# Will this change to a Trainium2 kernel pass its check?

The kernel runs 3 model parts in a row (bitnet, griffin, tinyllama) on the 8 cores of one Trainium2 chip. It is written with Tile and Bass and kept as a source tree under src/, which a build step joins into one file. The check builds it, runs it in the instruction-level simulator with the race detector on, and compares the outputs with a reference. The source before the change passes.

## The change

~~~diff
--- a/src/bitnet/ffn.py
+++ b/src/bitnet/ffn.py
@@ -61,8 +61,7 @@
     for i in range(3):
         ex.gather(gathered[i][:], jobs[i].tiles[3][:])
     mine = jobs[3].tiles[3][:REST]
-    ex.gather(gathered[3][0:REST, 1:9, :], mine)
-    ex.gather(gathered[3][REST_AT:REST_ROWS, 0:8, :], mine)
+    ex.gather_all([(gathered[3][0:REST, 1:9, :], mine), (gathered[3][REST_AT:REST_ROWS, 0:8, :], mine)])
 def down(k, chunks, weights, x1, done):
     y = []
     def finish(i):
--- a/src/bitnet/layer.py
+++ b/src/bitnet/layer.py
@@ -20,7 +20,6 @@
     prepare(k)
     table = angles.load_angles(k)
     angles.double(k, table)
-    k.last_head = load_last_head(k)
     return x, gain, table, mask
 def turned_input(k, x, gain):
     k.sums = k.tile("b_ss")
@@ -39,26 +38,23 @@
     return tables, rope.finish(tables), qkv.turn_values(k, 0, vT, rstd)
 def attention(k, hT, rstd, table, mask):
     w, last, chunks = k.stream, [k.tile(f"b_{n}4T") for n in "kv"], [k.tile(f"b_mix{i}") for i in range(3)]
-    with exchange(k, last) as ex:
+    last_head, share = load_last_head(k), slice(0, 2 * qkv.KV_SHARE)
+    with exchange(k, [*last, *chunks], 4) as ex:
         tables, keys, values = pair_keys_values(k, hT, rstd, table)
-        rope0 = qkv.query(k, 0, hT, w["b_wq"])
-        share = qkv.project_all(k, "kv", hT, k.last_head, slice(0, 2 * qkv.KV_SHARE))
-        query0 = rope0.finish(tables, k.nc.vector)
+        half_tables, k.mask, half = angles.half_tables(k, tables), attend.half_mask(k, mask), k.tile("b_hT_half")
+        embed.take_half(k, half[:], hT)
+        query0 = qkv.query(k, 0, hT, w["b_wq"]).finish(tables, k.nc.vector)
+        rope1 = qkv.query(k, 1, hT, w["b_wq"])
+        rows0 = attend.Rows(k, 0, attend.scores(k, 0, query0, keys))
+        share = qkv.project_all(k, "kv", hT, last_head, share)
+        query1 = rope1.finish(tables)
         qkv.send_last_head(k, ex, share, last)
-    banks0 = attend.scores(k, 0, query0, keys)
-    half_tables, k.mask, half = angles.half_tables(k, tables), attend.half_mask(k, mask), k.tile("b_hT_half")
-    embed.take_half(k, half[:], hT)
-    rows0 = attend.Rows(k, 0, banks0).normalized()
-    with exchange(k, chunks) as ex:
-        rope1 = qkv.query(k, 1, hT, w["b_wq"])
-        query1 = rope1.finish(tables)
-        turned0 = attend.turn(k, 0, rows0)
+        turned0 = attend.turn(k, 0, rows0.normalized())
         rope2 = qkv.query(k, 2, half, w["b_wq"])
-        last_rope = qkv.Rope(k, 1, "b_kT1", last[0], in_psum=False)
         ex.gather(chunks[0][:], attend.mix(k, 0, turned0, values)[:])
         rows1 = attend.Rows(k, 1, attend.scores(k, 1, query1, keys))
         query2 = rope2.finish(half_tables)
-        last_keys = last_rope.finish(tables)
+        last_keys = qkv.Rope(k, 1, "b_kT1", last[0], in_psum=False).finish(tables)
         rows1 = rows1.normalized()
         banks2 = attend.scores(k, 2, query2, last_keys)
         turned1 = attend.turn(k, 1, rows1)
@@ -75,7 +71,7 @@
     hidden = [k.tile(f"b_hid{i}") for i in range(4)]
     ffn.clear_rests(k, hidden)
     keep_warm(k, 2.5)
-    with exchange(k, hidden, 5) as ex:
+    with exchange(k, hidden) as ex:
         rstd = Rstd(k, "b_n2", handover.rows, D, power=1)
         ffn.up(k, ex, hidden, handover.chunks, rstd, w["b_wg"], w["b_wu"], rest)
     w.window(IN_DOWN, hidden[1][:, 0, :])
--- a/src/bitnet/qkv.py
+++ b/src/bitnet/qkv.py
@@ -11,8 +11,7 @@
 def send_last_head(k, ex, ps, gathered):
     mine = k.tile("b_kv4_mine")
     evacuate(k, mine[:], ps, engine="act")
-    for i, out in enumerate(gathered):
-        ex.gather(out[:], mine[i * KV_SHARE : (i + 1) * KV_SHARE, :], GATHER_ROWS)
+    ex.gather_all([(out[:], mine[i * KV_SHARE : (i + 1) * KV_SHARE, :]) for i, out in enumerate(gathered)], GATHER_ROWS)
 def turn_values(k, i, vT, rstd):
     out, ps = k.tile(f"b_v{i}"), k.arena.half("vt")
     for t, (t0, n) in enumerate(TOKENS):
--- a/src/common/exchange.py
+++ b/src/common/exchange.py
@@ -12,11 +12,14 @@
     def _next(self):
         self.used += 1
         return self.cc.sems[self.used - 1]
-    def gather(self, dst, src, pattern=GATHER, **sizes):
-        sem = self._next()
-        inc = self.cc.remote_dma_broadcast_einops(dst, src, remote_sem=sem, repeat=pattern, sizes=sizes or None)
-        self.k.tc.add_to_no_dep_group(SENDS, self.cc.last_trigger.ins)
-        self.cc.wait_inc(sem, inc, acquire=[dst])
+    def gather(self, dst, src, pattern=GATHER):
+        self.gather_all([(dst, src)], pattern)
+    def gather_all(self, pairs, pattern=GATHER):
+        sem, inc = self._next(), 0
+        for dst, src in pairs:
+            inc += self.cc.remote_dma_broadcast_einops(dst, src, remote_sem=sem, repeat=pattern)
+            self.k.tc.add_to_no_dep_group(SENDS, self.cc.last_trigger.ins)
+        self.cc.wait_inc(sem, inc, acquire=[dst for dst, _ in pairs])
     def to_first(self, whole, pairs):
         sem, pool = self._next(), [mybir.EngineType.Pool]
         for arm in self.k.tc.SwitchCoreId(pool):
--- a/src/common/stream.py
+++ b/src/common/stream.py
@@ -37,7 +37,9 @@
             weight.step = weight.tiles[0].shape[1]
     def window(self, n, after=None, sent=None):
         if sent is not None:
-            self.k.nc.sync.dma_start(out=self.k.arena.made[sent][0:1, 0:8], in_=self.k.zeros[0:1, 0:8])
+            tile = self.k.arena.made[sent]
+            at = (slice(0, 1), *[0] * (len(tile.shape) - 2), slice(0, 8))
+            self.k.nc.sync.dma_start(out=tile[at], in_=self.k.zeros[0:1, 0:8])
         if after is not None:
             tile = self.k.tile(f"landed{n}")
             reads_gathered(self.k, self.k.nc.sync.dma_start(out=tile[:], in_=after[0:1, 0:8]))
--- a/src/griffin/layer.py
+++ b/src/griffin/layer.py
@@ -5,7 +5,7 @@
 from src.common.warm import keep_warm
 from src.griffin import branches, ffn, gates
 from src.griffin.config import D
-from src.windows import IN_GATES, IN_OUT, IN_PROJECT, IN_UP2
+from src.windows import IN_DOWN2, IN_GATES, IN_OUT, IN_PROJECT, IN_UP2
 def run(k, y0, handover, rates, conv, last_output, send_next):
     w, x = k.stream, [y0[i][:, 0:256] for i in range(2)]
     gathered = [k.tile(f"g_u{i}") for i in range(2)]
@@ -15,13 +15,12 @@
     with exchange(k, gathered) as ex:
         rstd = Rstd(k, "g_n1", handover.rows, D)
         own_u, side = branches.branches(k, ex, gathered, handover.chunks, rstd, w["g_wu"], w["g_wy"], conv)
-    with exchange(k, last_output.rest, stream="outputs") as ex:
-        last_output.send(ex)
     w.window(IN_GATES, gathered[0][:, 0, :])
     gates.load_table(k, 0, AF.Exp)
-    last_output.turn(0)
     z = [k.tile(f"g_z{i}") for i in range(2)]
-    with exchange(k, z) as ex:
+    with exchange(k, [*z, *last_output.rest]) as ex:
+        last_output.send(ex)
+        last_output.turn(0)
         gates.recurrence(k, ex, z, gathered, w["g_wr"], w["g_wi"], own_u, side, rates)
     w.window(IN_OUT, z[0][:, 0, :])
     last_output.turn(1)
@@ -35,11 +34,12 @@
     with exchange(k, hidden) as ex:
         started = ffn.start_up(k, handover.chunks, Rstd(k, "g_n2", handover.rows, D), w["g_wg"], w["g_wup"])
         ffn.finish_up(k, ex, hidden, handover.chunks, started, w["g_wup"])
-    w.window(IN_PROJECT, hidden[2][:, 0, :])
+    w.window(IN_DOWN2, hidden[1][:, 0, :])
     gathered = k.tile("t_x")
     keep_warm(k, 3.0)
     with exchange(k, [gathered]) as ex:
         y = ffn.down(k, hidden, w["g_wd"], x1)
         send_next(ex, gathered, y)
+    w.window(IN_PROJECT, sent="t_x_mine")
     return y, gathered
 
--- a/src/tinyllama/attend.py
+++ b/src/tinyllama/attend.py
@@ -68,11 +68,10 @@
             dst = out[g * HEAD : (g + 1) * HEAD, :, parity::2]
             evacuate(k, dst, src.rearrange("p a h -> p h a"))
     return out
-def attend(k, ex, gathered, roped, v, blocks, kT, weights, meanwhile):
+def attend(k, ex, gathered, roped, v, blocks, kT, weights):
     v_row = k.tile("t_v_row")
     k.stream.issue(v_row, [(v_row[:].rearrange("o b e -> o (b e)"), v[:])], [v])
     place_queries(k, roped, blocks, kT)
-    meanwhile()
     past = arrange(k, weights["t_vp_raw"], "t_vp")
     banks = [scores(k, t, blocks, kT) for t in range(2)]
     rows = [softmax(k, t, banks[t]) for t in range(2)]
--- a/src/tinyllama/layer.py
+++ b/src/tinyllama/layer.py
@@ -9,7 +9,8 @@
         arranged = lambda: cache.arrange(k, w["t_kp_raw"], "t_kp")
         roped, v, past = qkv.queries_key_value(k, x, w, tables, arranged)
         kT = cache.turn_keys(k, past)
-        attend.attend(k, ex, mixed, roped, v, blocks, kT, w, lambda: send_out(ex))
+        attend.attend(k, ex, mixed, roped, v, blocks, kT, w)
+        send_out(ex)
         store_outs()
         keep_warm(k, 3.5)
         wo.output_projection(k, ex, mixed, w["t_wo"], residual, every)
--- a/src/windows.py
+++ b/src/windows.py
@@ -1,4 +1,4 @@
-START, AFTER_MIX, IN_UP, IN_DOWN, IN_BRANCHES, IN_GATES, IN_OUT, IN_UP2, IN_PROJECT = range(9)
+START, AFTER_MIX, IN_UP, IN_DOWN, IN_BRANCHES, IN_GATES, IN_OUT, IN_UP2, IN_DOWN2, IN_PROJECT = range(10)
 WINDOWS = [
     ["b_wk", "b_wv", "b_wq", "b_wo", "b_wg"],
     ["b_wu:3"],
@@ -8,7 +8,8 @@
     ["g_wi:1", "g_wo", "g_wg:3"],
     ["g_wg:1", "g_wup:1"],
     ["g_wup:3", "g_wd"],
-    ["t_wk", "t_wv", "t_wq", "t_kp_raw", "t_vp_raw", "t_wo"],
+    ["t_wk", "t_wv", "t_wq:1"],
+    ["t_wq:1", "t_kp_raw", "t_vp_raw", "t_wo"],
 ]
-LANDED = range(IN_UP, len(WINDOWS))
+LANDED = range(IN_UP, IN_PROJECT)
 
~~~

## Review

The change merges gathers under one semaphore, moves weight windows and joins exchanges. Which files make up src/, so that the memory, semaphore and queue code can be located?

~~~text
$ wc -l src/*
    1 src/NAME
   37 src/banks.py
   28 src/bitnet/angles.py
   58 src/bitnet/attend.py
   22 src/bitnet/config.py
   64 src/bitnet/embed.py
   80 src/bitnet/ffn.py
  105 src/bitnet/layer.py
   75 src/bitnet/plan.py
   34 src/bitnet/qkv.py
   48 src/bitnet/result.py
   55 src/bitnet/weights.py
   35 src/bitnet/wo.py
  206 src/build.py
   43 src/common/arena.py
   14 src/common/base.py
   30 src/common/consts.py
   49 src/common/exchange.py
   20 src/common/gated.py
   27 src/common/handover.py
   26 src/common/kernel.py
   24 src/common/linear.py
   55 src/common/norms.py
    7 src/common/outputs.py
   12 src/common/rope.py
   30 src/common/section.py
    6 src/common/softmax.py
   68 src/common/stream.py
   16 src/common/transpose.py
   43 src/common/vectors.py
   11 src/common/warm.py
   55 src/griffin/branches.py
   10 src/griffin/config.py
   54 src/griffin/ffn.py
   53 src/griffin/gates.py
   44 src/griffin/layer.py
   46 src/griffin/plan.py
   17 src/griffin/result.py
   11 src/griffin/weights.py
   22 src/inputs.py
    5 src/main.py
   46 src/schedule.py
   15 src/tinyllama/angles.py
   81 src/tinyllama/attend.py
   25 src/tinyllama/cache.py
   13 src/tinyllama/config.py
   15 src/tinyllama/layer.py
   38 src/tinyllama/plan.py
   46 src/tinyllama/qkv.py
   17 src/tinyllama/weights.py
   26 src/tinyllama/wo.py
   13 src/windows.py
 1981 total
~~~

The listing gave 51 or so source files, with src/common/exchange.py at 49 lines holding the class that the change edits. How does the exchange pick its semaphores, how many does it reserve by default, and what does the third argument to exchange mean?

~~~text
$ cat -n src/common/exchange.py | sed -n '1,49p'
1	from contextlib import contextmanager
2	from concourse.replica_groups import get_cc_xor_peer_info
3	from concourse import mybir
4	from src.common.base import GROUP, RANKS
5	GATHER = "R p c -> S p R c"
6	GATHER_TOKENS = "R p t c -> S p t R c"
7	GATHER_ROWS = "R p c -> S (R p) c"
8	SENDS = "sends"
9	class Exchange:
10	    def __init__(self, k, cc):
11	        self.k, self.cc, self.used = k, cc, 0
12	    def _next(self):
13	        self.used += 1
14	        return self.cc.sems[self.used - 1]
15	    def gather(self, dst, src, pattern=GATHER, **sizes):
16	        sem = self._next()
17	        inc = self.cc.remote_dma_broadcast_einops(dst, src, remote_sem=sem, repeat=pattern, sizes=sizes or None)
18	        self.k.tc.add_to_no_dep_group(SENDS, self.cc.last_trigger.ins)
19	        self.cc.wait_inc(sem, inc, acquire=[dst])
20	    def to_first(self, whole, pairs):
21	        sem, pool = self._next(), [mybir.EngineType.Pool]
22	        for arm in self.k.tc.SwitchCoreId(pool):
23	            rank = arm.logical % RANKS
24	            if rank:
25	                to = get_cc_xor_peer_info(arm.logical, rank, node_id_4=arm.node_id_4)
26	                for slot, source in pairs:
27	                    self.cc.remote_dma(
28	                        slot(rank),
29	                        source,
30	                        remote_sem=sem,
31	                        pid=to.peer_pid,
32	                        routing_id=to.peer_routing_id,
33	                        dma_engine_mask=to.peer_dma_mask,
34	                    )
35	            else:
36	                self.cc.wait_entry_barrier(synchronizes=[whole])
37	                peers = (get_cc_xor_peer_info(arm.logical + r, r, node_id_4=arm.node_id_4) for r in range(1, RANKS))
38	                engines = sum(bin(peer.peer_dma_mask).count("1") for peer in peers)
39	                self.cc.wait_inc(sem, engines * len(pairs), acquire=[whole])
40	def reads_gathered(k, inst):
41	    k.tc.declare_no_dep(inst.ins, group=SENDS, reason="the arrivals cover the data")
42	    return inst
43	@contextmanager
44	def exchange(k, outs, gathers=None, stream=None):
45	    if stream is None:
46	        k.exchanges += 1
47	        stream = "ab"[k.exchanges % 2]
48	    with k.tc.collective(replica_groups=GROUP, shared_outs=[o[:] for o in outs], sems=gathers or len(outs), stream=stream) as cc:
49	        yield Exchange(k, cc)
~~~

Lines 12 to 14 hand out cc.sems in order, and line 48 reserves gathers or len(outs) of them; streams a and b alternate by k.exchanges, and the old outputs exchange did not count. Which gathers does the attention body of src/bitnet/layer.py issue, and in what order?

~~~text
$ cat -n src/bitnet/layer.py | sed -n '1,80p'
1	from src.bitnet import angles, attend, embed, ffn, qkv, wo
2	from src.bitnet.config import D, SCALE
3	from src.bitnet.weights import load_last_head
4	from src.common.base import OP
5	from src.common.consts import Consts
6	from src.common.exchange import exchange
7	from src.common.handover import HandOver
8	from src.common.kernel import Rank
9	from src.common.norms import Rstd
10	from src.common.warm import keep_warm, prepare
11	from src.windows import AFTER_MIX, IN_BRANCHES, IN_DOWN, IN_UP, START
12	def load(k, after_input):
13	    x, gain = embed.load_input(k)
14	    after_input()
15	    k.rank = Rank(k.nc.sync)
16	    k.stream.window(START)
17	    k.rank_dve = Rank(k.nc.vector)
18	    k.consts = Consts(k)
19	    mask = attend.make_mask(k)
20	    prepare(k)
21	    table = angles.load_angles(k)
22	    angles.double(k, table)
23	    k.last_head = load_last_head(k)
24	    return x, gain, table, mask
25	def turned_input(k, x, gain):
26	    k.sums = k.tile("b_ss")
27	    embed.squares(k, x, 0, "act")
28	    embed.squares(k, x, 1, "dve")
29	    hT = embed.turn_input(k, x, gain)
30	    embed.squares(k, x, 2, "act")
31	    return hT, embed.norm(k)
32	def pair_keys_values(k, hT, rstd, table):
33	    w, vT = k.stream, k.tile("b_vT")
34	    rope = qkv.Rope(k, 0, "b_kT0", qkv.project_all(k, "kv", hT, w["b_wk"]))
35	    k.nc.scalar.copy(vT[:], qkv.project_all(k, "kv", hT, w["b_wv"]))
36	    k.scaled_sign = k.tile("b_scaled_sign")
37	    k.nc.vector.tensor_scalar(k.scaled_sign[:], k.consts.sign[:], SCALE**0.5, None, op0=OP.mult)
38	    tables = angles.turn_angles(k, table, embed.spread_norm(k, rstd))
39	    return tables, rope.finish(tables), qkv.turn_values(k, 0, vT, rstd)
40	def attention(k, hT, rstd, table, mask):
41	    w, last, chunks = k.stream, [k.tile(f"b_{n}4T") for n in "kv"], [k.tile(f"b_mix{i}") for i in range(3)]
42	    with exchange(k, last) as ex:
43	        tables, keys, values = pair_keys_values(k, hT, rstd, table)
44	        rope0 = qkv.query(k, 0, hT, w["b_wq"])
45	        share = qkv.project_all(k, "kv", hT, k.last_head, slice(0, 2 * qkv.KV_SHARE))
46	        query0 = rope0.finish(tables, k.nc.vector)
47	        qkv.send_last_head(k, ex, share, last)
48	    banks0 = attend.scores(k, 0, query0, keys)
49	    half_tables, k.mask, half = angles.half_tables(k, tables), attend.half_mask(k, mask), k.tile("b_hT_half")
50	    embed.take_half(k, half[:], hT)
51	    rows0 = attend.Rows(k, 0, banks0).normalized()
52	    with exchange(k, chunks) as ex:
53	        rope1 = qkv.query(k, 1, hT, w["b_wq"])
54	        query1 = rope1.finish(tables)
55	        turned0 = attend.turn(k, 0, rows0)
56	        rope2 = qkv.query(k, 2, half, w["b_wq"])
57	        last_rope = qkv.Rope(k, 1, "b_kT1", last[0], in_psum=False)
58	        ex.gather(chunks[0][:], attend.mix(k, 0, turned0, values)[:])
59	        rows1 = attend.Rows(k, 1, attend.scores(k, 1, query1, keys))
60	        query2 = rope2.finish(half_tables)
61	        last_keys = last_rope.finish(tables)
62	        rows1 = rows1.normalized()
63	        banks2 = attend.scores(k, 2, query2, last_keys)
64	        turned1 = attend.turn(k, 1, rows1)
65	        rows2 = attend.Rows(k, 2, banks2)
66	        ex.gather(chunks[1][:], attend.mix(k, 1, turned1, values)[:])
67	        last_values = qkv.turn_values(k, 1, last[1], rstd)
68	        turned2 = attend.turn(k, 2, rows2.normalized())
69	        ex.gather(chunks[2][:].rearrange("p a (b t) -> p (a b) t", b=2), attend.mix(k, 2, turned2, last_values)[:])
70	    return chunks
71	def feed_forward(k, x1, handover, meanwhile):
72	    w = k.stream
73	    rest = ffn.rest_weights(k, w["b_wg"], w["b_wu"])
74	    meanwhile()
75	    hidden = [k.tile(f"b_hid{i}") for i in range(4)]
76	    ffn.clear_rests(k, hidden)
77	    keep_warm(k, 2.5)
78	    with exchange(k, hidden, 5) as ex:
79	        rstd = Rstd(k, "b_n2", handover.rows, D, power=1)
80	        ffn.up(k, ex, hidden, handover.chunks, rstd, w["b_wg"], w["b_wu"], rest)
~~~

Lines 58, 66 and 69 of src/bitnet/layer.py hold three mix gathers and line 47 the last head, so four semaphores suit the merged attention exchange. The hazards here are the placement of b_mix0 to b_mix2 under the longer exchange, and slot reuse. Where does src/bitnet/plan.py place its tiles?

~~~text
$ cat -n src/bitnet/plan.py | sed -n '1,75p'
1	from src.bitnet.config import HALF, KV_SHARE, OWN, OWN_HIDDEN, REST_ROWS, T, TILES
2	from src.common.base import BF, F32, P
3	from src.common.norms import rstd_plan
4	from src.common.stream import weight_plan
5	THREE = range(3)
6	WIDTH = (T, T, HALF)
7	ROWS = [
8	    *[(f"b_wg_{i}", [P, 4, OWN_HIDDEN], BF, 0, 4) for i in range(5)],
9	    *[(f"b_wu_{i}", [P, 4, OWN_HIDDEN], BF, 0, 4) for i in range(5)],
10	    *[(f"b_wr_{i}", [P, 4, REST_ROWS], BF, 3, 4) for i in range(5)],
11	    *[(f"b_wd_{i}", [P, 8, OWN], BF, 1, 5) for i in THREE],
12	    ("b_wd_3", [P, 4, OWN], BF, 1, 5),
13	]
14	PLAN = [
15	    *[(f"b_x{t}", [P, 2560], BF, 0, 0) for t in THREE],
16	    *[(f"b_junk{t}", [P, 2560], BF, 0, 0) for t in THREE],
17	    ("b_gain_bf", [P, TILES], BF, 0, 0),
18	    ("b_gain", [P, TILES], F32, 0, 0),
19	    ("b_xown", [P, 3, 256], BF, 0, 2),
20	    ("b_xshared", [P, 2, P], BF, 0, 2),
21	    ("b_ss", [P, 3], F32, 0, 0),
22	    ("b_rstd", [P, 3], F32, 0, 2),
23	    ("b_rspread", [P, T], F32, 0, 1),
24	    ("b_rdiag", [P, T], F32, 0, 1),
25	    ("b_angles", [P, 2, 3, P], BF, 0, 1),
26	    ("b_scaled_sign", [P, 1], F32, 0, 1),
27	    ("b_hT", [P, TILES, T], BF, 0, 2),
28	    ("b_hT_half", [P, TILES, HALF], BF, 1, 2),
29	    *[(f"b_{n}_all", [P, T], F32, 1, 2) for n in ("cos", "sin")],
30	    *[(f"b_{n}_half", [P, HALF], F32, 1, 2) for n in ("cos", "sin")],
31	    *[(f"b_w{n}_0", [P, TILES, P], BF, 0, 1) for n in "kv"],
32	    ("b_w4", [P, TILES, 2 * KV_SHARE], BF, 0, 2),
33	    *weight_plan("b_wq", TILES, OWN, 4, 0, 2),
34	    *weight_plan("b_wo", TILES, OWN, 4, 0, 3),
35	    *ROWS,
36	    *[(f"b_xT{i}", [P, WIDTH[i]], BF, 2, 3) for i in THREE],
37	    ("b_vT", [P, T], BF, 1, 1),
38	    ("b_kv4_mine", [2 * KV_SHARE, T], BF, 1, 3),
39	    *[(f"b_{n}4T", [P, T], BF, 1, 2) for n in "kv"],
40	    *[(f"b_v{i}", [P, 3, P], BF, 1, 2) for i in range(2)],
41	    ("b_mask", [P, 608], BF, 0, 2),
42	    ("b_mask_half", [P, 2, T], BF, 0, 2),
43	    *[(f"b_kT{i}", [P, T], BF, 1, 2) for i in range(2)],
44	    *[(f"b_qT{i}", [P, WIDTH[i]], BF, 1, 2) for i in THREE],
45	    *[(f"b_rope_{n}{i}", [P, T], F32, 1, 1 if i == 0 else 2) for n in ("sw", "a", "b") for i in range(5)],
46	    *[(f"b_p{i}_{t}", [P, T], BF, 2, 2) for i in THREE for t in THREE],
47	    *[(f"b_pT{i}", [P, 3, WIDTH[i]], BF, 2, 2) for i in THREE],
48	    *[(f"b_stat{i}", [P, 3, 3], F32, 2, 2) for i in THREE],
49	    *[(f"b_mix_mine{i}", [P, WIDTH[i]], BF, 2, 3) for i in THREE],
50	    *[(f"b_mix{i}", [P, 8, T], BF, 2, 3) for i in range(2)],
51	    ("b_mix2", [P, 4, T], BF, 2, 3),
52	    *[(f"b_mixh{i}", [P, 8, HALF], BF, 3, 3) for i in range(2)],
53	    ("b_mixh2", [P, 4, HALF], BF, 3, 3),
54	    *[(f"b_x1_{i}", [P, WIDTH[i]], F32, 3, 5) for i in THREE],
55	    *[(f"b_x1_mine{i}", [P, WIDTH[i]], BF, 3, 4) for i in THREE],
56	    *[(f"b_sq{i}", [P, WIDTH[i]], BF, 3, 3) for i in THREE],
57	    *[(f"b_x1g{i}", [P, 8, T], BF, 3, 4) for i in range(2)],
58	    ("b_x1g2", [P, 4, T], BF, 3, 4),
59	    ("b_row", [1, T], F32, 3, 4),
60	    ("b_rows", [8, T], F32, 3, 4),
61	    *rstd_plan("b_n2", T, 4, 4),
62	    *[(f"b_h_{n}{i}", [P, T], F32, 4, 4) for n in "abc" for i in range(4)],
63	    ("b_h_d3", [P, T], F32, 4, 4),
64	    *[(f"b_hid_mine{i}", [P, T], BF, 4, 5) for i in range(4)],
65	    *[(f"b_hid{i}", [P, 8, T], BF, 4, 5) for i in THREE],
66	    ("b_hid3", [P, 9, T], BF, 4, 5),
67	    *[(f"b_hidh{i}", [P, 8, HALF], BF, 5, 5) for i in THREE],
68	    ("b_hidh3", [P, 4, HALF], BF, 5, 5),
69	    *[(f"b_y{i}", [P, WIDTH[i]], BF, 5, 8) for i in THREE],
70	    ("b_y_tail", [64, 256], BF, 5, 8),
71	    ("b_y_half", [P, 2, P], BF, 5, 8),
72	    ("b_y_main", [P, 2, 2048], BF, 5, 13),
73	    ("b_y_tails", [64, 8, 256], BF, 5, 13),
74	    ("b_y_shared", [P, 8, 2, P], BF, 5, 13),
75	]
~~~

The tiles named in the change are made through k.tile and k.arena. What does src/common/arena.py do when two tiles share bytes?

~~~text
$ cat -n src/common/arena.py | sed -n '1,43p'
1	from src.common.base import BF, F32, P, size_of
2	LIMIT = 207 * 1024
3	BANK_BYTES = 2048
4	class Entry:
5	    def __init__(self, name, shape, dtype, born, dies):
6	        self.name, self.shape, self.dtype, self.born, self.dies = name, list(shape), dtype, born, dies
7	        size = size_of(dtype)
8	        for n in shape[1:]:
9	            size *= n
10	        self.size = -(-size // 32) * 32
11	        self.offset = None
12	def place(entries: list[Entry], limit: int = LIMIT) -> int:
13	    top, done = 0, []
14	    for e in sorted(entries, key=lambda e: (-e.size, e.born, e.name)):
15	        spot = 0
16	        for other in sorted((o for o in done if o.born <= e.dies and e.born <= o.dies), key=lambda o: o.offset):
17	            if other.offset - spot >= e.size:
18	                break
19	            spot = max(spot, other.offset + other.size)
20	        e.offset = spot
21	        done.append(e)
22	        top = max(top, spot + e.size)
23	    assert top <= limit, f"SBUF plan needs {top} bytes a partition, {limit} are there"
24	    return top
25	class Arena:
26	    def __init__(self, sbuf, psum, entries: list[tuple], banks: dict[str, tuple]):
27	        self.sbuf, self.psum, self.banks, self.uses, self.made = sbuf, psum, banks, {}, {}
28	        self.entries = {e[0]: Entry(*e) for e in entries}
29	        assert len(self.entries) == len(entries), "two entries of one name"
30	        self.top = place(list(self.entries.values()))
31	    def tile(self, name: str):
32	        e = self.entries.pop(name)
33	        self.made[name] = tile = self.sbuf.tile(e.shape, e.dtype, name=name, tag=name, offset=e.offset)
34	        return tile
35	    def bank(self, name: str, dtype=F32):
36	        n = self.uses[name] = self.uses.get(name, -1) + 1
37	        bank = self.banks[name][n % len(self.banks[name])]
38	        shape = [P, BANK_BYTES // size_of(dtype)]
39	        return self.psum.tile(shape, dtype, name=f"{name}_{n}", tag=f"{name}_{bank}", offset=bank * BANK_BYTES)
40	    def half(self, name: str):
41	        return self.bank(name, BF)
42	def usage(entries) -> list[int]:
43	    return [sum(e.size for e in entries if e.born <= s <= e.dies) for s in range(14)]
~~~

Plans give born and dies stages, the function place of src/common/arena.py packs by size, largest first, then born, and b_mix tiles are born at stage 2 though the joined exchange opens at stage 1. The hazard is that b_mix bytes are shared with tiles dying at stage 1. Which sizes set the offsets (T, TILES, OWN, HALF)?

~~~text
$ cat -n src/bitnet/config.py | sed -n '1,22p'
1	from src.common.base import token_tiles
2	T = 320
3	HALF = 160
4	D = 2560
5	TILES = 20
6	KV_HEADS = 5
7	KV_SHARE = 16
8	SCALE = 0.088388348
9	TOKENS = token_tiles(T)
10	HALF_TOKENS = token_tiles(HALF)
11	OWN = 384
12	OWN_HIDDEN = 432
13	REST = 48
14	REST_AT = 64
15	REST_ROWS = REST_AT + REST
16	TWO, SHARED = 256, 2048
17	def model_chunks(chunks, tokens=slice(None)):
18	    first = [[(2 * r + i, chunks[i][:, r, tokens]) for r in range(8)] for i in (0, 1)]
19	    return first + [[(16 + a, chunks[2][:, a, tokens]) for a in range(4)]]
20	def hidden_chunks(chunks):
21	    full = [[(8 * i + r, chunks[i][:, r, :]) for r in range(8)] for i in (0, 1, 2)]
22	    return full + [[(24 + a, chunks[3][:REST_ROWS, 2 * a + 1, :]) for a in range(4)]]
~~~

With T 320 and TILES 20, b_mix0 (stages 2 to 3) does not exclude b_rope_*0, b_vT, b_wk_0 or b_wv_0 (dying at 1), so their bytes may coincide. Which rope tiles does qkv.Rope take for its index in src/bitnet/qkv.py?

~~~text
$ cat -n src/bitnet/qkv.py | sed -n '1,34p'
1	from src.bitnet.config import KV_SHARE, T, TILES, TOKENS
2	from src.common.base import P
3	from src.common.exchange import GATHER_ROWS
4	from src.common.linear import project
5	from src.common.rope import rotate, swap
6	from src.common.transpose import evacuate, transpose
7	def project_all(k, use, hT, weights, columns=slice(0, P)):
8	    ps = k.arena.bank(use)[: columns.stop - columns.start, 0 : hT.shape[2]]
9	    project(k, ps, weights, columns, [(j, hT[:, j, :]) for j in range(TILES)])
10	    return ps
11	def send_last_head(k, ex, ps, gathered):
12	    mine = k.tile("b_kv4_mine")
13	    evacuate(k, mine[:], ps, engine="act")
14	    for i, out in enumerate(gathered):
15	        ex.gather(out[:], mine[i * KV_SHARE : (i + 1) * KV_SHARE, :], GATHER_ROWS)
16	def turn_values(k, i, vT, rstd):
17	    out, ps = k.tile(f"b_v{i}"), k.arena.half("vt")
18	    for t, (t0, n) in enumerate(TOKENS):
19	        transpose(k, ps[:n, t * P : (t + 1) * P], vT[:, t0 : t0 + n])
20	    for t, (t0, n) in enumerate(TOKENS):
21	        evacuate(k, out[:n, t, :], ps[:n, t * P : (t + 1) * P], rstd[:n, t : t + 1], engine=("dve", "act", "dve")[t])
22	    return out
23	def scratch(k, i, width=T):
24	    return [k.tile(f"b_rope_{n}{i}")[:, 0:width] for n in ("sw", "a", "b")]
25	class Rope:
26	    def __init__(self, k, n, name, heads, in_psum=True):
27	        self.k, self.name, self.heads, self.scratch = k, name, heads, scratch(k, n, heads.shape[1])
28	        swap(k, self.scratch[0], heads, in_psum)
29	    def finish(self, tables, engine=None):
30	        out = self.k.tile(self.name)
31	        rotate(self.k, out[:], self.heads, tables, self.scratch, engine or self.k.nc.gpsimd)
32	        return out
33	def query(k, i, hT, weights):
34	    return Rope(k, 2 + i, f"b_qT{i}", project_all(k, "q", hT, weights, slice(i * P, (i + 1) * P)))
~~~

Offsets worked from the plan: b_hT_half ends at 12800+6400=19200, so b_mix0 is 19200 to 24320. What do the pages in docs/ say of overlapping tiles, of tiles at an offset and of slots waiting on each other?

~~~text
$ grep -rnE 'overlap|offset=|release.*(slot|tile)|(slot|tile).*release|deadlock' docs
(library or docs, not printed)
~~~

The grep pointed to docs/trainium-docs/programming-models/02-tile.md lines 48 to 87, where a first write waits for the tiles written earlier on the same bytes. The hazard is that b_vT and b_rope_*0 are first written after the ready signal lists b_mix0. What happens there to an overlapping tile listed in shared_outs?

~~~text
$ cat -n docs/trainium-docs/programming-models/02-tile.md | sed -n '46,90p'
(library or docs, not printed)
~~~

How does the collective's opening in lib/concourse/tile.py use shared_outs and the barrier signal?

~~~text
$ grep -rnE 'shared_outs|release=|synchronizes=|barrier_signals' lib/concourse/tile.py
(library or docs, not printed)
~~~

The page says a first write waits for the last use of tiles written earlier on its bytes, and, under pool reuse, that the signal which permits other cores' writes into a tile must name that tile; the grep pointed to lib/concourse/tile.py lines 2429 to 2528 for it. What release does the ready signal carry?

~~~text
$ cat -n lib/concourse/tile.py | sed -n '2426,2505p'
(library or docs, not printed)
~~~

For a group that is not an HBM sibling pair, the first ready signal carries release=shared_aps at the opening, lines 2429 and 2487 of lib/concourse/tile.py; whether that is a first write was not shown. A first write under b_mix0 would wait for the last use of b_mix0, so where does src/bitnet/wo.py read the gathered chunks?

~~~text
$ cat -n src/bitnet/wo.py | sed -n '1,35p'
1	from src.bitnet.config import HALF, T, TWO, model_chunks
2	from src.bitnet.embed import take_half
3	from src.common.base import OP, P
4	from src.common.linear import Output
5	COLUMNS = (slice(0, TWO, 2), slice(1, TWO, 2), slice(TWO, TWO + P))
6	def own_outputs(k, weights, name):
7	    return [Output(k.arena.bank(name)[:, 0:width], weights, c) for c, width in zip(COLUMNS, (T, T, HALF))]
8	def project_own(k, outputs, chunks, halves, early, done):
9	    half = []
10	    for n in range(early):
11	        for out in outputs[:2]:
12	            out.add(k, chunks[n], False)
13	        half.append(halves(n))
14	        outputs[2].add(k, half[n], False)
15	    half += [halves(n) for n in range(early, len(chunks))]
16	    rest = [s for c in chunks[early:] for s in c]
17	    for i in (0, 1):
18	        outputs[i].add(k, rest, True)
19	        done(i)
20	    outputs[2].add(k, [s for h in half[early:] for s in h], True)
21	    done(2)
22	def output_projection(k, ex, handover, chunks, weights, xT):
23	    x1 = []
24	    def done(i):
25	        x1.append(k.tile(f"b_x1_{i}"))
26	        k.nc.vector.tensor_tensor(x1[i][:], outputs[i].view, xT[i][:], op=OP.add)
27	        handover.send(ex, i, x1[i][:], k.vectors("bitnet_g_m3") if i == 2 else k.vectors("bitnet_g_m", i), k.consts.ones[:])
28	    def halves(n):
29	        half = k.tile(f"b_mixh{n}")
30	        take_half(k, half[:], chunks[n])
31	        return [(tile, half[:, j, :]) for j, (tile, _) in enumerate(model_chunks(chunks)[n])]
32	    outputs = own_outputs(k, weights, "wo")
33	    project_own(k, outputs, model_chunks(chunks), halves, 2, done)
34	    handover.send_squares(ex)
35	    return x1
~~~

src/bitnet/wo.py line 30 reads chunks after attention; it was not shown outright that the ready signal is the first write of b_mix0. The other hazards were not all followed to their deciding lines. Does the build find the cycle over the bytes of b_mix0?

## Verdict

1. The change lists b_mix0 to b_mix2 in the exchange opened ahead of pair_keys_values; formerly they entered the second exchange (layer.py line 52), after the key rope.
2. In plan.py b_mix0 lives in stages 2 to 3, b_rope_*0 and b_vT in stage 1, so place in src/common/arena.py lets them share. b_hT ends at 12800 and b_hT_half at 12800+6400=19200. b_mix0 takes 19200 to 19200+5120=24320. The first b_rope_*0 tile, 320*4=1280 bytes, first fits at 19200 too.
3. For a group that is not an HBM sibling pair, the first ready signal names shared_outs in its release= at the opening. The Tile page makes a first write wait for the last use of tiles written earlier on its bytes.
4. The risk that weighs most: if the signal counts as the first write of b_mix0, which is likely but was not read outright, then qkv.py line 28, filling the key scratch, waits for b_mix0's last use, in wo.py line 30 or later. That read needs the gather of mix 0, hence the keys and that scratch: a cycle. Otherwise peers' writes would race with the rope.
5. Counts: the merged exchange has four gathers and four semaphores (exchange.py lines 12 to 14). The landed names remain 2 to 8.
6. Open: PSUM bank order, Griffin's joined exchange, the t_x_mine window and tinyllama's late send; each is judged less likely to fire.

Forecast: deadlock.

## The check

~~~text
tile_stack_bitnet_griffin_tinyllama.py: 50 modules, 1826 lines
E   concourse.bass_interp.DeadlockException: Deadlock detected!
E   Tile b_rope_sw0_411 (needed by I-414, InstTensorCopy from src/common/rope.py:4) is waiting for a slot of tag 'b_rope_sw0' (without tag= or offset=, a tile's tag is its name) of pool 'sbuf' (bufs=1); live tiles on the bytes of that tag's free slots: b_mix0_378.
E   If tiles on the same bytes must be live at the same time, give one of them other bytes, for example with offset= or a larger ring window.
Core 0 deadlocked waiting for tile slot b_rope_sw0_411 (space=SB, bytes=163840, tag=Some("b_rope_sw0_sbuf_95")) in I-414
(cores stuck: [0]; every core's waits and its program are in check.log)
1 failed
~~~

## Finding the cause

The check named b_rope_sw0 waiting for bytes held by b_mix0. A likely cure is b_mix born at stage 1. Which callers of gather exist, as the change dropped its sizes, and which uses of the exchange stand beside them?

~~~text
$ grep -rnE '\.gather(_all)?\(|to_first\(|exchange\(|\.rest\b' src
src/griffin/gates.py:53:        ex.gather(gathered[i][:], mine[:])
src/griffin/layer.py:15:    with exchange(k, gathered) as ex:
src/griffin/layer.py:21:    with exchange(k, [*z, *last_output.rest]) as ex:
src/griffin/layer.py:29:    with exchange(k, handover.outs) as ex:
src/griffin/layer.py:34:    with exchange(k, hidden) as ex:
src/griffin/layer.py:40:    with exchange(k, [gathered]) as ex:
src/griffin/result.py:14:    ex.to_first(out[:], [(lambda r: out[:, r], mine[:])])
src/griffin/ffn.py:47:        ex.gather(chunk[:], job.tiles[3][:])
src/griffin/branches.py:46:        ex.gather(gathered[i][:], mine[:])
src/common/handover.py:22:        ex.gather(chunk, send)
src/common/handover.py:27:        ex.gather(self.rows[:], self.row[:], GATHER_ROWS)
src/common/exchange.py:16:        self.gather_all([(dst, src)], pattern)
src/common/exchange.py:23:    def to_first(self, whole, pairs):
src/common/exchange.py:47:def exchange(k, outs, gathers=None, stream=None):
src/tinyllama/layer.py:8:    with exchange(k, [mixed, out, every]) as ex:
src/tinyllama/attend.py:80:    ex.gather(gathered[:], mine[:], "R p h b -> S p R h b")
src/tinyllama/wo.py:25:    ex.to_first(every[:], [(lambda r: every[:, r], y[:])])
src/tinyllama/qkv.py:11:    ex.gather(gathered[:], mine[:], "R p i b -> S p R i b")
src/bitnet/layer.py:42:    with exchange(k, [*last, *chunks], 4) as ex:
src/bitnet/layer.py:54:        ex.gather(chunks[0][:], attend.mix(k, 0, turned0, values)[:])
src/bitnet/layer.py:62:        ex.gather(chunks[1][:], attend.mix(k, 1, turned1, values)[:])
src/bitnet/layer.py:65:        ex.gather(chunks[2][:].rearrange("p a (b t) -> p (a b) t", b=2), attend.mix(k, 2, turned2, last_values)[:])
src/bitnet/layer.py:74:    with exchange(k, hidden) as ex:
src/bitnet/layer.py:79:    with exchange(k, handover.outs) as ex:
src/bitnet/layer.py:98:    with exchange(k, handover.outs) as ex:
src/bitnet/result.py:31:        self.rest = k.tile("b_y_tails"), k.tile("b_y_shared")
src/bitnet/result.py:35:        for out, source in zip(self.rest, self.mine):
src/bitnet/result.py:37:            ex.to_first(out[:], [(lambda r, out=out: out[:, r], source[:])])
src/bitnet/result.py:39:        return stores(self.k, self.main, *self.rest)
src/bitnet/ffn.py:62:        ex.gather(gathered[i][:], jobs[i].tiles[3][:])
src/bitnet/ffn.py:64:    ex.gather_all([(gathered[3][0:REST, 1:9, :], mine), (gathered[3][REST_AT:REST_ROWS, 0:8, :], mine)])
src/bitnet/qkv.py:14:    ex.gather_all([(out[:], mine[i * KV_SHARE : (i + 1) * KV_SHARE, :]) for i, out in enumerate(gathered)], GATHER_ROWS)
~~~

How many semaphores does last_output.send of src/bitnet/result.py take in the exchange with z?

~~~text
$ cat -n src/bitnet/result.py | sed -n '1,48p'
1	from src.bitnet.config import HALF_TOKENS, TWO
2	from src.common.base import P
3	from src.common.exchange import reads_gathered
4	from src.common.transpose import evacuate, transpose
5	FIRST = 256
6	def turn_rest(k, y):
7	    tail, half = k.tile("b_y_tail"), k.tile("b_y_half")
8	    k.nc.gpsimd.memset(half[:, 1, :], 0.0)
9	    ps = k.arena.half("y")
10	    for i in range(2):
11	        transpose(k, ps[:64, i * P : (i + 1) * P], y[i][:, FIRST:])
12	    evacuate(k, tail[:].rearrange("t (p i) -> t i p", i=2), ps[:64, 0:TWO].rearrange("t (i p) -> t i p", i=2))
13	    ps = k.arena.half("y")
14	    for t, (t0, n) in enumerate(HALF_TOKENS):
15	        transpose(k, ps[:n, t * P : (t + 1) * P], y[2][:, t0 : t0 + n])
16	        evacuate(k, half[:n, t, :], ps[:n, t * P : (t + 1) * P])
17	    return tail, half
18	def turn_main(k, chunks, main, t):
19	    for group in range(2):
20	        ps = k.arena.half("y")
21	        for r in range(4):
22	            for i, chunk in enumerate(chunks):
23	                at, source = (2 * r + i) * P, chunk[:, 4 * group + r, t * P : (t + 1) * P]
24	                reads_gathered(k, transpose(k, ps[:, at : at + P], source))
25	        out = main[:, t, group * 1024 : (group + 1) * 1024]
26	        evacuate(k, out.rearrange("t (r p i) -> t r i p", r=4, i=2), ps[:].rearrange("t (r i p) -> t r i p", r=4, i=2))
27	class Output:
28	    def __init__(self, k, y, chunks):
29	        self.k, self.chunks, self.main = k, chunks, k.tile("b_y_main")
30	        self.mine = turn_rest(k, y)
31	        self.rest = k.tile("b_y_tails"), k.tile("b_y_shared")
32	    def turn(self, t):
33	        turn_main(self.k, self.chunks, self.main, t)
34	    def send(self, ex):
35	        for out, source in zip(self.rest, self.mine):
36	            self.k.nc.gpsimd.tensor_copy(out[:, 0], source[:])
37	            ex.to_first(out[:], [(lambda r, out=out: out[:, r], source[:])])
38	    def stores(self):
39	        return stores(self.k, self.main, *self.rest)
40	def stores(k, main, tails, shared):
41	    out = k.outs[0]
42	    pairs = [(out[t * P : (t + 1) * P, 0:2048], main[:, t, :]) for t in range(2)]
43	    pairs.append((out[FIRST:, 0:2048], tails[:].rearrange("p r c -> p (r c)")))
44	    halves = out.rearrange("(b t) c -> b t c", b=2)[:, :, 2048:2560].rearrange("b t (a c) -> b t a c", a=4)
45	    for t, (t0, n) in enumerate(HALF_TOKENS):
46	        source = shared[:n, :, t, :].rearrange("p (a b) c -> p b a c", b=2)
47	        pairs += [(halves[b, t0 : t0 + n], source[:, b]) for b in range(2)]
48	    return pairs
~~~

Does check.log print further tiles or cycles beyond the pair b_rope_sw0 and b_mix0?

~~~text
$ grep -rnE 'waiting for a slot|live tiles|Deadlock|deadlocked|b_mix|b_vT|b_wk|blocked' check.log
2:Core 0, ins I-415, InstTensorCopy from src/common/rope.py:5 deadlocked waiting for instruction I-414, InstTensorCopy from src/common/rope.py:4 to start in instruction I-415
3:Core 0, ins I-437, InstTensorCopy from src/bitnet/layer.py:34 deadlocked waiting for instruction I-415, InstTensorCopy from src/common/rope.py:5 to start in instruction I-437
4:Core 0, ins I-449, InstTensorCopy from src/common/norms.py:15 deadlocked waiting for instruction I-437, InstTensorCopy from src/bitnet/layer.py:34 to start in instruction I-449
5:Core 0, ins I-455, InstTensorScalarPtr from src/bitnet/angles.py:22 deadlocked waiting for instruction I-449, InstTensorCopy from src/common/norms.py:15 to complete in instruction I-455
6:Core 0, ins I-461, InstTensorScalarPtr from src/bitnet/angles.py:22 deadlocked waiting for instruction I-449, InstTensorCopy from src/common/norms.py:15 to complete in instruction I-461
7:Core 0, ins I-461, InstTensorScalarPtr from src/bitnet/angles.py:22 deadlocked waiting for instruction I-455, InstTensorScalarPtr from src/bitnet/angles.py:22 to start in instruction I-461
8:Core 0, ins I-463, InstTensorTensor from src/common/rope.py:10 deadlocked waiting for instruction I-414, InstTensorCopy from src/common/rope.py:4 to complete in instruction I-463
9:Core 0, ins I-463, InstTensorTensor from src/common/rope.py:10 deadlocked waiting for instruction I-455, InstTensorScalarPtr from src/bitnet/angles.py:22 to complete in instruction I-463
10:Core 0, ins I-463, InstTensorTensor from src/common/rope.py:10 deadlocked waiting for instruction I-415, InstTensorCopy from src/common/rope.py:5 to complete in instruction I-463
11:Core 0, ins I-463, InstTensorTensor from src/common/rope.py:10 deadlocked waiting for instruction I-461, InstTensorScalarPtr from src/bitnet/angles.py:22 to start in instruction I-463
12:Core 0, ins I-464, InstTensorTensor from src/common/rope.py:11 deadlocked waiting for instruction I-414, InstTensorCopy from src/common/rope.py:4 to complete in instruction I-464
13:Core 0, ins I-464, InstTensorTensor from src/common/rope.py:11 deadlocked waiting for instruction I-415, InstTensorCopy from src/common/rope.py:5 to complete in instruction I-464
14:Core 0, ins I-464, InstTensorTensor from src/common/rope.py:11 deadlocked waiting for instruction I-461, InstTensorScalarPtr from src/bitnet/angles.py:22 to complete in instruction I-464
15:Core 0, ins I-465, InstTensorTensor from src/common/rope.py:12 deadlocked waiting for instruction I-463, InstTensorTensor from src/common/rope.py:10 to complete in instruction I-465
16:Core 0, ins I-465, InstTensorTensor from src/common/rope.py:12 deadlocked waiting for instruction I-464, InstTensorTensor from src/common/rope.py:11 to complete in instruction I-465
17:Core 0, ins I-468, InstMatmult from src/common/transpose.py:4 deadlocked waiting for instruction I-437, InstTensorCopy from src/bitnet/layer.py:34 to complete in instruction I-468
[cut]
~~~

Does src/banks.py give the banks of q, kv and the scores enough places for the new order in attention?

~~~text
$ cat -n src/banks.py | sed -n '1,37p'
1	BANKS = {
2	    "turn": (0, 1, 2, 3, 4, 5, 6),
3	    "kv": (7, 0, 1),
4	    "vt": (2, 3),
5	    "spread": (4,),
6	    "angle": (5, 6),
7	    "q": (3, 0, 7),
8	    "s": (4, 5, 6, 4, 5, 6, 0, 1),
9	    "pT": (2, 3, 4),
10	    "mix": (1, 7, 5),
11	    "own": (4, 5),
12	    "vec": (5,),
13	    "wo": (7, 0, 6),
14	    "down": (3, 4, 5),
15	    "sq": (1, 2),
16	    "tot": (1,),
17	    "rest": (2,),
18	    "gu": (3, 4, 5, 6, 7, 0),
19	    "y": (2, 3, 4),
20	    "uy": (5, 6, 7, 0),
21	    "ri": (1, 2, 3, 4),
22	    "go": (5, 6),
23	    "gd": (7, 0),
24	    "kT": (2, 3, 4),
25	    "tx": (5,),
26	    "tq": (6,),
27	    "tk": (7,),
28	    "tv": (0,),
29	    "trs": (1,),
30	    "qT": (5,),
31	    "ts": (2, 3, 4, 6),
32	    "tp": (7, 0),
33	    "tm": (1,),
34	    "two": (5,),
35	    "tangle": (2,),
36	    "warm": (3, 0, 0, 0, 2, 3),
37	}
~~~

Which tiles and bank names do attend.scores, Rows, turn and mix of src/bitnet/attend.py use?

~~~text
$ cat -n src/bitnet/attend.py | sed -n '1,58p'
1	from src.bitnet.config import HALF, HALF_TOKENS, T, TOKENS
2	from src.common.base import OP, P
3	from src.common.consts import NEG
4	from src.common.softmax import exponentials, scale_rows
5	from src.common.transpose import evacuate, transpose
6	def make_mask(k):
7	    mask = k.tile("b_mask")
8	    k.nc.gpsimd.memset(mask[:], 0.0)
9	    k.nc.gpsimd.affine_select(mask[:], mask[:], pattern=[[-1, 608]], compare_op=OP.is_ge, fill=NEG, base=288, channel_multiplier=1)
10	    return mask
11	def half_mask(k, mask):
12	    out, rank = k.tile("b_mask_half"), k.rank_dve
13	    for t in range(2):
14	        k.nc.vector.tensor_copy(out[:, t, :], mask[:, rank.at(rank.other * HALF + P * (1 - t), T)])
15	    return out
16	def row_tiles(i):
17	    return [(t0, n, T) for t0, n in HALF_TOKENS] if i == 2 else [(t0, n, t0 + n) for t0, n in TOKENS]
18	def scores(k, i, qT, kT):
19	    nc, c, banks = k.nc, k.consts, []
20	    for t, (t0, n, keys) in enumerate(row_tiles(i)):
21	        ps = k.arena.bank("s")
22	        nc.tensor.matmul(ps[:n, 0:keys], qT[:, t0 : t0 + n], kT[:, 0:keys], start=True, stop=False)
23	        mask, at = (k.mask[:n, t, :], 0) if i == 2 else (c.causal[:n, :n], t0)
24	        nc.tensor.matmul(ps[:n, at:keys], c.ident[:n, :n], mask, start=False, stop=True)
25	        banks.append(ps)
26	    return banks
27	class Rows:
28	    def __init__(self, k, i, banks):
29	        self.k, self.tiles, self.stat, self.out = k, row_tiles(i), k.tile(f"b_stat{i}"), []
30	        k.nc.vector.memset(self.stat[:, 1, :], 1.0)
31	        for t, (t0, n, keys) in enumerate(self.tiles):
32	            p = k.tile(f"b_p{i}_{t}")
33	            exponentials(k, p[:n, 0:keys], banks[t][:n, 0:keys], self.stat[:n, 0, t : t + 1], self.stat[:n, 1, t : t + 1])
34	            self.out.append(p)
35	    def normalized(self):
36	        k, stat = self.k, self.stat
37	        k.nc.vector.reciprocal(stat[:, 2, :], stat[:, 1, :])
38	        for t, (_, n, keys) in enumerate(self.tiles):
39	            scale_rows(k, self.out[t][:n, 0:keys], stat[:n, 2, t : t + 1])
40	        return self.out
41	def turn(k, i, probabilities):
42	    out, width = k.tile(f"b_pT{i}"), HALF if i == 2 else T
43	    for r, (r0, m) in enumerate(TOKENS):
44	        ps, first = k.arena.half("pT"), 0 if i == 2 else r0
45	        for t, (t0, n, keys) in enumerate(row_tiles(i)):
46	            if keys > r0:
47	                transpose(k, ps[:m, t0 : t0 + n], probabilities[t][:n, r0 : r0 + m])
48	        evacuate(k, out[:m, r, first:width], ps[:m, first:width], engine=("act", "dve", "act")[r])
49	    return out
50	def mix(k, i, pT, values):
51	    out = k.tile(f"b_mix_mine{i}")
52	    width = out.shape[1]
53	    ps = k.arena.bank("mix")
54	    for r, (r0, m) in enumerate(TOKENS):
55	        first = 0 if i == 2 else r0
56	        k.nc.tensor.matmul(ps[:, first:width], values[:m, r, :], pT[:m, r, first:width], start=r == 0, stop=r == 2)
57	    evacuate(k, out[:], ps[:, 0:width], engine="act")
58	    return out
~~~

No caller of gather passes sizes; last_output.send takes two slots, one for each tile of rest, and src/banks.py gives each product of attention a bank whose former use comes earlier. check.log's first lines all hang on I-414 and what follows it. Does the check pass once the plan has b_mix born at stage 1?

The message names b_rope_sw0, needed by the copy at src/common/rope.py line 4, waiting for bytes held by b_mix0. The change line "with exchange(k, [*last, *chunks], 4) as ex:" (src/bitnet/layer.py line 42) lists b_mix0 to b_mix2 in shared_outs before pair_keys_values, so the ready signal likely takes their slots first. src/bitnet/plan.py lines 50 and 51 still have them born at stage 2, while line 45 lets b_rope_*0 die at 1, so place in src/common/arena.py puts b_mix0 and b_rope_sw0 on the same bytes. The key scratch then waits for the last use of b_mix0, which follows the mix gather, which follows the keys and so that scratch. Before, the exchange with chunks opened after the key rope. Birth at stage 1 keeps the bytes apart.

~~~diff
--- a/src/bitnet/plan.py
+++ b/src/bitnet/plan.py
@@ -47,8 +47,8 @@
     *[(f"b_pT{i}", [P, 3, WIDTH[i]], BF, 2, 2) for i in THREE],
     *[(f"b_stat{i}", [P, 3, 3], F32, 2, 2) for i in THREE],
     *[(f"b_mix_mine{i}", [P, WIDTH[i]], BF, 2, 3) for i in THREE],
-    *[(f"b_mix{i}", [P, 8, T], BF, 2, 3) for i in range(2)],
-    ("b_mix2", [P, 4, T], BF, 2, 3),
+    *[(f"b_mix{i}", [P, 8, T], BF, 1, 3) for i in range(2)],
+    ("b_mix2", [P, 4, T], BF, 1, 3),
     *[(f"b_mixh{i}", [P, 8, HALF], BF, 3, 3) for i in range(2)],
     ("b_mixh2", [P, 4, HALF], BF, 3, 3),
     *[(f"b_x1_{i}", [P, WIDTH[i]], F32, 3, 5) for i in THREE],
~~~

The plan should still fit its limit, the build should no longer find b_rope_sw0 waiting for b_mix0, and the check likely passes. The joined Griffin exchange and the t_x_mine window were not followed to the end and remain the likeliest source of another failure.

~~~text
tile_stack_bitnet_griffin_tinyllama.py: 50 modules, 1826 lines
Relative error of output 0 in the simulator: 5.014e-03
Relative error of output 1 in the simulator: 6.484e-03
Relative error of output 2 in the simulator: 6.537e-03
1 passed
~~~

## Why

The change lists b_mix0 to b_mix2 in the exchange that src/bitnet/layer.py opens before pair_keys_values. src/bitnet/plan.py still had them born at stage 2 and b_rope_sw0 dying at stage 1, so place in src/common/arena.py could give b_mix0 and b_rope_sw0 shared bytes. At the build, Tile's scheduler stopped with b_rope_sw0, needed at src/common/rope.py line 4, waiting for bytes of the live b_mix0, whose gather comes after the keys built with that scratch. With all three b_mix births moved to stage 1 and nothing else altered, the check passed; the runs do not isolate which birth was needed, nor show that the ready signal took the slot. In these runs b_mix0 listed before the key rope failed on shared bytes; listed after that rope, or before it with births at stage 1, it held.

Read before the verdict: src/common/exchange.py:1-49, src/bitnet/layer.py:1-80, src/bitnet/plan.py:1-75, src/common/arena.py:1-43, src/bitnet/config.py:1-22, src/bitnet/qkv.py:1-34, docs/trainium-docs/programming-models/02-tile.md:46-90, lib/concourse/tile.py:2426-2505, src/bitnet/wo.py:1-35.
